# Will this change to a Trainium2 kernel pass its check?

The kernel runs 3 model parts in a row (falcon, hunyuan, whisper) on the 8 cores of one Trainium2 chip. It is written with Tile and Bass and kept as a source tree under src/, which a build step joins into one file. The check builds it, runs it in the instruction-level simulator with the race detector on, and compares the outputs with a reference. The source before the change passes.

## The change

~~~diff
--- a/src/common/layout.py
+++ b/src/common/layout.py
@@ -36,7 +36,7 @@
     wmod345=R0, p=R4, cpt=R4 + 4096, mix2=R4 + 7168, mix2T=R4 + 9984, q2=R4 + 12096, x2b=R4 + 13632, csq=R4 + 15744,
     qc=R5, cT=R5 + 3072, x2rows=R5 + 5184, rall=R5 + 8000, x2tok=R5 + 11072, cAll=R3,
     w_up=R1, part=R1 + 16896, w_down=R0, gate=R0 + 16896, hid=R0 + 22528,
-    t4=R4, o=R4 + 5632, xb=R4 + 7168, u3=R4 + 17856, recv=R2, outg=R2 + 16896,
+    t4=R4, o=R4 + 5632, xb=R4 + 7168, u3=R4 + 17856, recv0=R1 + 25344, outg0=R1 + 28160, recv=R2, outg=R2 + 16896,
 )
 EARLY = [(E1, R2 - 1568), (E2, E3)]
 HUNYUAN_KEPT = [(E3, SHARED[0])]
@@ -47,7 +47,7 @@
     xot=(1, 2), mxt=(3,), acc=(0, 1, 2),
     cacc=(0, 1), cs=(3, 4, 7, 3, 0, 1, 4, 7), css=(2,), ctp=(5,), cpv=(6,), m2t=(2,), coacc=(0, 1, 7),
     mean=(3,), var=(4,), gps=(6, 7, 6), bps=(5,), xps=(6, 7),
-    up=(0, 1, 2, 3, 4, 5), dn=(0, 1, 2, 3, 4, 0, 1, 2, 3, 4, 0, 1, 2, 3, 4, 0, 1, 0),
+    up=(0, 1, 2, 3, 4, 5), dn=(6, 7, 6, 0, 1, 2) + (0, 1) * 6,
 )
 WHISPER = dict(
     mem0=R2, mem1=R2 + 2560, mem2=R2 + 5120,
@@ -55,7 +55,7 @@
 )
 WHISPER_EARLY = [(E1, R2), (E2, E3), (R4 + 9280, R4 + 17856)]
 WHISPER_BESIDE = [(R3, E2), (R1 + 7680, R1 + 16896), (R5, R5 + 11072), (R4 + 17856, R0), (R0 + 31744, R5),
-                  (R1 + 25344, R3), (R0 + 16896, R0 + 22528)]
+                  (R0 + 16896, R0 + 22528), (R2 + 16896, R2 + 19712)]
 WHISPER_BEHIND = [(R1 + 16896, R1 + 25344), (R0 + 26368, R0 + 31744), (R0 + 12800, R0 + 16896), (R4, R4 + 9280),
                   (R2 + 12800, R2 + 16896), (R2 + 19712, R1)]
 WHISPER_KEPT = WHISPER_BESIDE + WHISPER_BEHIND
@@ -90,10 +90,11 @@
     ffn = _of(HUNYUAN, w_up=16896, part=8448, w_down=16896, gate=5632, hid=9216, t4=6336, xb=2112, u3=4608,
               recv=33792, cAll=16896, rall=3072, x2tok=2112)
     _apart("whisper's first weights beside hunyuan's ffn", ffn + HUNYUAN_KEPT + WHISPER_EARLY)
-    down = _of(HUNYUAN, part=8448, w_down=16896, hid=9216, t4=5632, o=2112, recv=33792, x2tok=2112)
+    down = _of(HUNYUAN, part=8448, w_down=16896, hid=9216, t4=5632, o=2112, recv0=5632, recv=16896, x2tok=2112)
+    down.append((R2 + 19712, R2 + 33792))
     down += _of(WHISPER, memT=7680)
     _apart("whisper's first stages beside hunyuan's down projection", down + HUNYUAN_KEPT + WHISPER_EARLY + WHISPER_BESIDE)
     late = _of(WHISPER, memT=7680, w_up=12800, w_down=12800, w_coO=2560, w_coC=1280)
-    outg = (HUNYUAN["outg"], HUNYUAN["outg"] + 2816)
+    outg = (HUNYUAN["outg0"], HUNYUAN["outg0"] + 2816)
     _apart("whisper's x beside its own tiles", late + WHISPER_KEPT + WHISPER_EARLY + [outg])
 
--- a/src/hunyuan/ffn.py
+++ b/src/hunyuan/ffn.py
@@ -63,7 +63,7 @@
             copy(nc, ACT, part[:, cols], d)
             if cols.stop == D:
                 how = dict(rearrange="R p (S n) -> S p R n", sizes={"n": SL})
-                k.exchange.broadcast(k.recv[tt][:], part[:], "down", **how)
+                k.exchange.broadcast(k.recv[tt][:], part[:], "down" if tt else "sent", **how)
         return out
     def tile(self, tt):
         with self.k.nc.named_scope(f"down_tile{tt}"):
@@ -79,7 +79,7 @@
             nc.vector.tensor_tensor(t4[:, 1, :], t4[:, 0, :], k.gsl[:], ALU.mult)
             nc.vector.tensor_tensor(o[:], t4[:, 1, :], k.x2tok[:, tt, :], ALU.add)
             if tt == 0:
-                k.outg[tt].share(k.exchange, o[:], "down")
+                k.outg[tt].share(k.exchange, o[:], "sent")
                 k.outg[tt].store(nc.sync, k.out[block(tt), :])
             else:
                 k.outg[tt].to_rank0(k.exchange, o[:], own=True, group="down")
--- a/src/hunyuan/plan.py
+++ b/src/hunyuan/plan.py
@@ -65,7 +65,9 @@
     k.rall = k.at("rall", [128, 8, OWN], F32)
     k.x2tok = k.at("x2tok", [128, NT, SL], BF)
     k.cAll = [k.at("cAll", [128, 8, KT, HALF], BF, plus=8448 * hf) for hf in range(2)]
-    k.exchange.open(Block([k.m345, *k.cAll, k.rall, k.x2tok], 7))
+    k.recv = [k.at("recv0", [128, 8, SL], BF)]
+    k.outg = [Rows(k.at("outg0", [128, 8, SL], BF))]
+    k.exchange.open(Block([k.m345, *k.cAll, k.rall, k.x2tok, k.recv[0], k.outg[0]], 9))
     k.x2T = k.xpT
     alloc_cross(k)
     q2 = [cq_group(k, 0)]
@@ -106,7 +108,7 @@
     turn_mix2(k, 8, KT)
     warm_pe(k, 1, 4)
     co_part(k, accs, 8, KT)
-def ffn_up(k, meanwhile, load_next):
+def ffn_up(k, down, meanwhile, load_next):
     nc = k.nc
     centre(k)
     meanwhile[0]()
@@ -129,10 +131,16 @@
     own_gate(k)
     load_next()
     up_first(k, {4: lambda: residual_rows(k)})
-    for ht in range(HT):
-        up_second(k, ht)
+    up_second(k, 0)
+    up_second(k, 1)
+    down.tile(0)
+    up_second(k, 2)
+    up_second(k, 3)
+    up_second(k, 4)
+    down.finish(0)
+    up_second(k, 5)
 def down_tiles(k):
-    k.recv = [k.at("recv", [128, 8, SL], BF, plus=2816 * i) for i in range(NT)]
-    k.outg = [Rows(k.at("outg", [128, 8, SL], BF, plus=2816 * i)) for i in range(NT)]
-    return [*k.recv, *k.outg]
+    k.recv += [k.at("recv", [128, 8, SL], BF, plus=2816 * i) for i in range(1, NT)]
+    k.outg += [Rows(k.at("outg", [128, 8, SL], BF, plus=2816 * i)) for i in range(1, NT)]
+    return [*k.recv[1:], *k.outg[1:]]
 
--- a/src/schedule.py
+++ b/src/schedule.py
@@ -24,12 +24,12 @@
     hunyuan.to_x1(h)
     hunyuan.to_x2(h, lambda: load_ahead(w))
     pieces = [lambda: turn_ahead(w, 0), lambda: [turn_ahead(w, f) for f in (1, 2)]]
-    hunyuan.ffn_up(h, pieces, load_next=lambda: load_whisper(w))
+    down = Down(h)
+    hunyuan.ffn_up(h, down, pieces, load_next=lambda: load_whisper(w))
     tiles = [*hunyuan.down_tiles(h), *whisper.receive_tiles(w)]
-    program.exchange.open(Block(tiles, 13 + 20))
+    program.exchange.open(Block(tiles, 11 + 20))
     whisper.take_rows(w, h.outg[0])
     whisper.start(w)
-    down = Down(h)
     whisper.to_x1(w, down)
     whisper.to_cross_mix(w, down)
     whisper.to_output(w)
--- a/src/whisper/plan.py
+++ b/src/whisper/plan.py
@@ -48,75 +48,71 @@
     k.bg = background(k)
     k.bg.units.update(down.units)
     run, warm = k.bg.run, lambda n, bank=4: keep_warm(k, n, bank)
-    down.tile(0)
     down.tile(1)
     k.lnA, out = feature_columns(k, k.rowsA, "lnA", "lnA", F32)
     out()
     qkv_bias(k)
-    down.finish(0)
     load_rest(k)
-    down.tile(2)
-    down.finish(1)
     more_constants(k)
-    down.tile(3)
     ln1_normalize(k)
-    run("D40 D41")
+    run("D20 D21")
     ln1_transpose(k)
-    run("D42")
+    run("D22")
     out = residual_columns(k)
     project_qkv(k, 0)
     project_qkv(k, 1)
     out()
-    down.finish(2)
+    down.finish(1)
     evacuate_qk(k)
     swap_c(k)
     project_qkv(k, 2)
     self_transposes(k)
-    run("k_bias K00")
+    run("D30")
     self_scores(k, 0)
     self_scores(k, 1)
     evacuate_v(k)
-    run("K01 D50")
+    run("D31 D32")
     self_softmax(k, 0)
     self_softmax(k, 1)
     self_mix_transpose(k, (0, 1))
     self_mix(k, (0, 1))
     gather_mixO(k)
-    run("D51 K10")
+    run("D40 D41")
+    down.finish(2)
     self_transposes_c(k)
-    run("D52")
+    run("D42")
     self_scores(k, 2)
-    run("K11 M0")
+    run("D50")
     self_softmax(k, 2)
-    run("K20")
+    run("D51")
     self_mix_transpose(k, (2,))
     self_mix(k, (2,))
     gather_mixC(k)
     row_tables(k)
     late_constants(k)
-    run("K21 T30 T31")
+    run("D52 k_bias K00 K01")
     down.finish(3)
     down.store(1, 2, 3)
-    run("own K30")
+    run("own K10")
     k.res1 = residual(k, k.xb, 4, 0, "res1")
-    o_projection(k, lambda: run("K31"), lambda: run("T40"))
+    o_projection(k, lambda: run("K11"), lambda: run("M0"))
 def to_cross_mix(k, down):
     bg, run, warm = k.bg, k.bg.run, lambda n, bank: keep_warm(k, n, bank)
-    run("norms T41")
+    run("norms K20")
     down.finish(4)
-    run("M2 K40")
+    run("K21 T30")
     fold_cq(k)
     down.finish(5)
     down.store(4, 5)
     bg.loads += late_weights(k)
-    run("K41 T50")
+    run("T31 T40")
     spread_cq(k)
-    run("T51")
+    run("K30 K31 M2")
     swap_k(k, 0, 4)
     down.settle()
-    run("v_bias K50")
+    run("T41 T50 T51")
     cross_q(k)
-    run("K51 M4", load=False)
+    run("K40 K41 K50 K51 M4 v_bias", load=False)
     swap_cq(k)
     cross_q_tiles(k)
     bg.settle()
~~~

## Review

The change moves recv0 and outg0 into another region, opens them earlier, and sends tile 0 under a group named "sent". How does ffn.py write, send and read part, recv and the dn banks?

~~~text
$ cat -n src/hunyuan/ffn.py | sed -n '1,80p'
1	from src.common.base import ALU, AXX, BF, ENG, F32, block
2	from src.common.evacuate import ACT, copy, gelu, hi_lo
3	from src.common.ordering import scoped
4	from src.common.tensor import accumulate
5	from src.common.topology import arms
6	from src.hunyuan.config import D, HALF, HT, KT, NT, SL
7	def alloc_ffn(k):
8	    k.hid = k.at("hid", [128, HT, NT, 128], BF)
9	    k.u3 = k.ring("u3", [128, 8, HALF], F32, 3)
10	    k.t4 = k.ring("t4", [128, 4, SL], F32, 2)
11	    k.o = k.ring("o", [128, SL], BF, NT)
12	@scoped
13	def prepare_up(k, k0, k1):
14	    nc = k.nc
15	    if k0 == 0:
16	        s3 = k.s3 = k.keep("s3", [128, KT, 2], BF)
17	        hi_lo(nc, s3[:, :, 0], s3[:, :, 1], k.modT[:, KT:2 * KT])
18	        k.bps = k.bank("bps", [128, HT, 2], F32)
19	        k.bup = k.keep("bup", [128, HT])
20	    for kt in range(k0, k1):
21	        w, s, last = k.wup.row(kt), k.s3[:, kt, :], kt == KT - 1
22	        accumulate(nc, [(k.bps[:, ht, :], w[:, block(ht)], s, ht == 0 and kt == 0, last) for ht in range(HT)])
23	        nc.vector.tensor_scalar(k.wup.row(kt), k.wup.row(kt), k.modT[:, 2 * KT + kt:2 * KT + kt + 1], None, ALU.mult)
24	    if k1 == KT:
25	        nc.vector.tensor_reduce(k.bup[:], k.bps[:], AXX, ALU.add)
26	        nc.vector.tensor_tensor(k.bup[:], k.bup[:], k.vecT[:, k.vcol["b_up"]:k.vcol["b_up"] + HT], ALU.add)
27	def up_matmul(k, up, hf, ht, kts=None):
28	    k.wup.stationary(k.nc, up[:], lambda kt: k.cAll[hf][:, :, kt, :], block(ht), kts)
29	def up_finish(k, up, hf, ht):
30	    nc = k.nc
31	    u = k.u3.next()
32	    nc.vector.tensor_tensor(u[:], up[:], k.rall[:, :, HALF * hf:HALF * hf + HALF], ALU.mult)
33	    dst = k.hid[:, ht, 3 * hf:3 * hf + 3, :].rearrange("p i (r j) -> p r i j", r=8)
34	    gelu(nc, dst, u[:].rearrange("p r (i j) -> p r i j", j=16), k.bup[:, ht:ht + 1])
35	@scoped
36	def up_first(k, meanwhile):
37	    ups = [k.bank("up", [128, 8, HALF], F32) for ht in range(HT)]
38	    for kt in range(KT):
39	        for ht in range(HT):
40	            up_matmul(k, ups[ht], 0, ht, [kt])
41	        if kt in meanwhile:
42	            meanwhile[kt]()
43	    for ht in range(HT):
44	        up_finish(k, ups[ht], 0, ht)
45	@scoped
46	def up_second(k, ht):
47	    up = k.bank("up", [128, 8, HALF], F32)
48	    up_matmul(k, up, 1, ht)
49	    up_finish(k, up, 1, ht)
50	class Down:
51	    def __init__(self, k):
52	        self.k, self.parts = k, {}
53	        self.units = {f"D{tt}{c}": (lambda tt=tt, c=c: self.chunk(tt, c)) for tt in range(NT) for c in range(3)}
54	    def chunk(self, tt, c):
55	        k, nc = self.k, self.k.nc
56	        if c == 0:
57	            at = ("part", 2816 * tt) if tt < 3 else ("recv", 2816 * (tt - 3))
58	            self.parts[tt] = k.at(at[0], [128, D], BF, "part", plus=at[1])
59	        part, cols = self.parts[tt], slice(512 * c, min(512 * c + 512, D))
60	        d = k.bank("dn", [128, 512], F32)[:, 0:cols.stop - cols.start]
61	        k.wdn.moving(nc, d, lambda ht: k.hid[:, ht, tt, :], cols)
62	        def out():
63	            copy(nc, ACT, part[:, cols], d)
64	            if cols.stop == D:
65	                how = dict(rearrange="R p (S n) -> S p R n", sizes={"n": SL})
66	                k.exchange.broadcast(k.recv[tt][:], part[:], "down", **how)
67	        return out
68	    def tile(self, tt):
69	        with self.k.nc.named_scope(f"down_tile{tt}"):
70	            for c in range(3):
71	                self.chunk(tt, c)()
72	    def finish(self, tt):
73	        k, nc = self.k, self.k.nc
74	        with nc.named_scope(f"down_finish{tt}"):
75	            r, o, t4 = k.recv[tt], k.o.next(), k.t4.next()
76	            nc.vector.tensor_tensor(t4[:], r[:, 0:4, :], r[:, 4:8, :], ALU.add)
77	            nc.vector.tensor_tensor(t4[:, 0:2, :], t4[:, 0:2, :], t4[:, 2:4, :], ALU.add)
78	            nc.vector.tensor_tensor(t4[:, 0, :], t4[:, 0, :], t4[:, 1, :], ALU.add)
79	            nc.vector.tensor_tensor(t4[:, 1, :], t4[:, 0, :], k.gsl[:], ALU.mult)
80	            nc.vector.tensor_tensor(o[:], t4[:, 1, :], k.x2tok[:, tt, :], ALU.add)
~~~

The change opens recv0 and outg0 in the earlier block. Which offsets, regions and banks does layout.py give all tiles?

~~~text
$ cat -n src/common/layout.py | sed -n '1,80p'
1	KB = 1024
2	END = 207 * KB + 512
3	SHARED = (209920, END)
4	FALCON = dict(
5	    w_up0=0, w_up1=16 * KB,
6	    x_late=0,
7	    h_in=16 * KB,
8	    w_o=32 * KB,
9	    mix_in=48 * KB,
10	    outbuf=32 * KB,
11	    own=76 * KB,
12	    h2=64 * KB,
13	    x2=80 * KB,
14	    mix_src=88 * KB,
15	    x=92 * KB, xn=100 * KB, h=108 * KB, w_qkv=124 * KB, v=148 * KB, ka=153 * KB, qa=161 * KB, pt=169 * KB,
16	    mix=181 * KB, junk=182 * KB,
17	    w_up2=92 * KB, w_up3=108 * KB, w_down1=124 * KB, w_down2=140 * KB, recv=156 * KB, part=168 * KB,
18	    rest=181 * KB,
19	)
20	FALCON_KEPT = [(189 * KB, SHARED[0])]
21	FALCON_BANKS = dict(acc=(0, 1), s0=(2,), s1=(3,), st=(4,), pv=(6, 7))
22	R4 = 0
23	R0 = R4 + 24640
24	R5 = R0 + 32768
25	E1 = R5 + 13824
26	R2 = E1 + 21440
27	R1 = R2 + 34144
28	R3 = R1 + 30976
29	E2 = R3 + 16896
30	E3 = E2 + 23904
31	HUNYUAN = dict(
32	    wmod01=R2, bm01r=R2 + 11264, wqkv=R2 + 16896, bqkvr=R2 + 28512, cond=R2 + 29568, hrows=R2 + 29920,
33	    bqkv=R2 - 1056, sq=R2 - 1568, ss=R2 - 1184, hT=R2, zn=R2 + 30048, wmod2=R3 + 9856, z=R3 + 5632,
34	    w_o=R1, w_cq=R0, w_co=R2, qT=R4, kT=R4 + 3072, V=R4 + 6144, pt=R4 + 8288, mix=R4 + 22112,
35	    memx=R3, wckv=R5 + 8192,
36	    wmod345=R0, p=R4, cpt=R4 + 4096, mix2=R4 + 7168, mix2T=R4 + 9984, q2=R4 + 12096, x2b=R4 + 13632, csq=R4 + 15744,
37	    qc=R5, cT=R5 + 3072, x2rows=R5 + 5184, rall=R5 + 8000, x2tok=R5 + 11072, cAll=R3,
38	    w_up=R1, part=R1 + 16896, w_down=R0, gate=R0 + 16896, hid=R0 + 22528,
39	    t4=R4, o=R4 + 5632, xb=R4 + 7168, u3=R4 + 17856, recv=R2, outg=R2 + 16896,
40	)
41	EARLY = [(E1, R2 - 1568), (E2, E3)]
42	HUNYUAN_KEPT = [(E3, SHARED[0])]
43	HUNYUAN_BANKS = dict(
44	    condT=(5,), modps=(6, 7, 3), b01ps=(5,), bqkvps=(6,), turnh=(4,), turnv=(0,),
45	    tp=(4, 5, 6, 7),
46	    se=(0, 1, 2, 0, 1, 5), s=(0, 1), st=(2, 4), row=(7,), pv=(6,),
47	    xot=(1, 2), mxt=(3,), acc=(0, 1, 2),
48	    cacc=(0, 1), cs=(3, 4, 7, 3, 0, 1, 4, 7), css=(2,), ctp=(5,), cpv=(6,), m2t=(2,), coacc=(0, 1, 7),
49	    mean=(3,), var=(4,), gps=(6, 7, 6), bps=(5,), xps=(6, 7),
50	    up=(0, 1, 2, 3, 4, 5), dn=(0, 1, 2, 3, 4, 0, 1, 2, 3, 4, 0, 1, 2, 3, 4, 0, 1, 0),
51	)
52	WHISPER = dict(
53	    mem0=R2, mem1=R2 + 2560, mem2=R2 + 5120,
54	    memT=R1, w_up=R0, w_down=R2, w_coO=R0 + 22528, w_coC=R0 + 25088,
55	)
56	WHISPER_EARLY = [(E1, R2), (E2, E3), (R4 + 9280, R4 + 17856)]
57	WHISPER_BESIDE = [(R3, E2), (R1 + 7680, R1 + 16896), (R5, R5 + 11072), (R4 + 17856, R0), (R0 + 31744, R5),
58	                  (R1 + 25344, R3), (R0 + 16896, R0 + 22528)]
59	WHISPER_BEHIND = [(R1 + 16896, R1 + 25344), (R0 + 26368, R0 + 31744), (R0 + 12800, R0 + 16896), (R4, R4 + 9280),
60	                  (R2 + 12800, R2 + 16896), (R2 + 19712, R1)]
61	WHISPER_KEPT = WHISPER_BESIDE + WHISPER_BEHIND
62	WHISPER_BANKS = dict(
63	    lnA=(5,), hT=(7, 5), b_qkv=(2,), xres=(3,), qk=(6,), v=(7,),
64	    qkT=(5,), qkcT=(7,), s=(6, 5, 7), sPT=(6,), smix=(5,),
65	    ahead=(2, 0, 1), memT=(0, 1), kv=(2, 3, 4), kv_late=(6, 7),
66	    x=(5, 6), gram=(7,),
67	    cqrows=(0,), cqgb=(5,), cq=(7,), cqT=(7,), cqcT=(5,),
68	    cs=(0, 3), PT=(0, 3, 1, 4), norm=(0,), co=(2,), coc=(5,),
69	    upgb=(4,), x2t=(7,), up=(0, 1, 2, 3, 4), dn=(7, 5, 0), ln3=(6,), red=(4,),
70	)
71	def _apart(what, spans):
72	    spans = sorted(spans)
73	    for (_, end), (start, _) in zip(spans, spans[1:]):
74	        assert end <= start, (what, end, start)
75	def _of(places, **sizes):
76	    return [(places[key], places[key] + size) for key, size in sizes.items()]
77	def check():
78	    for kept in (FALCON_KEPT, HUNYUAN_KEPT + EARLY, WHISPER_KEPT + WHISPER_EARLY):
79	        _apart("spans of a layer", kept + [SHARED])
80	    down = _of(FALCON, w_up0=32 * KB, outbuf=32 * KB, h2=12 * KB, own=3 * KB, x2=8 * KB, w_down1=32 * KB,
~~~

With the diff, layout lines 36 to 50 place recv0 and outg0 past part, and the dn banks 6 and 7 beside up banks 0 to 5. The diff also reorders the calls of whisper's plan.py. What are these calls before the change, up to the self softmax?

~~~text
$ cat -n src/whisper/plan.py | sed -n '1,80p'
1	from src.common.base import BF, F32, NC
2	from src.common.handover import Rows
3	from src.whisper.background import background, swap_k, swap_v
4	from src.whisper.config import CW, D, HF, NF, NK, T, TC
5	from src.whisper.context import core_registers, keep_warm
6	from src.whisper.cross_attn import (
7	    co_projection, cross_mix, cross_norm, cross_out, cross_q, cross_q_tiles, cross_qc_tile, cross_scores,
8	    cross_softmax, cross_spread, cross_transpose, fold_cq, gather_cmix, spread_cq, swap_cq,
9	)
10	from src.whisper.loads import late_weights, load_rest
11	from src.whisper.mlp import exchange_partials, final_residual, fold_up, gather_output, mlp, reduce_columns
12	from src.whisper.project import o_projection, residual, residual_columns
13	from src.whisper.self_attn import (
14	    gather_mixC, gather_mixO, evacuate_qk, evacuate_v, ln1_normalize, ln1_transpose, project_qkv, self_mix,
15	    self_mix_transpose, self_scores, self_softmax, self_transposes, self_transposes_c, swap_c,
16	)
17	from src.whisper.vectors import constants, feature_columns, late_constants, more_constants, qkv_bias, row_tables
18	def take_rows(k, rows):
19	    k.x = rows.view(D, tokens=slice(0, T))
20	def receive_tiles(k):
21	    k.qkc_in = k.keep("qkc_in", [T, 2, 32], BF)
22	    k.cqc = k.keep("cqc", [T, 64], BF)
23	    k.MO = k.keep("MO", [128, NC, T], BF)
24	    k.MC = k.keep("MC", [128, 2, T], BF)
25	    k.X1 = k.keep("X1", [128, NK, T], BF)
26	    k.kx = k.keep("kx", [128, HF], BF)
27	    k.kco = k.keep("kco", [128, HF], BF)
28	    k.kcr = k.keep("kcr", [128, HF], BF)
29	    k.vr = k.keep("vr", [128, NF, 192], BF)
30	    k.vo = k.keep("vo", [128, NF, 128], BF)
31	    k.CO = k.keep("CO", [128, NC, T], BF)
32	    k.CM = k.keep("CM", [64, NC, TC], BF)
33	    k.X2 = k.keep("X2", [128, NK, T], BF)
34	    k.ST1 = k.keep("ST1", [T, NC, 2])
35	    k.ST2 = k.keep("ST2", [T, NC, 2])
36	    k.Y3 = k.keep("Y3", [128, NK * T], BF)
37	    k.OUT = Rows(k.keep("OUT", [T, NC, CW], BF))
38	    shared = [
39	        k.qkc_in, k.cqc, k.MO, k.MC, k.X1, k.kx, k.kcr, k.vr, k.vo, k.CO, k.CM, k.X2, k.ST1, k.ST2, k.Y3, k.OUT,
40	    ]
41	    k.first += [t[:] for t in shared if t is not k.OUT]
42	    return shared
43	def start(k):
44	    k.nc.scalar.preload_act_table_set("natural_log_exp_and_others")
45	    core_registers(k)
46	    constants(k)
47	def to_x1(k, down):
48	    k.bg = background(k)
49	    k.bg.units.update(down.units)
50	    run, warm = k.bg.run, lambda n, bank=4: keep_warm(k, n, bank)
51	    down.tile(0)
52	    down.tile(1)
53	    k.lnA, out = feature_columns(k, k.rowsA, "lnA", "lnA", F32)
54	    out()
55	    qkv_bias(k)
56	    down.finish(0)
57	    load_rest(k)
58	    down.tile(2)
59	    down.finish(1)
60	    more_constants(k)
61	    down.tile(3)
62	    ln1_normalize(k)
63	    run("D40 D41")
64	    ln1_transpose(k)
65	    run("D42")
66	    out = residual_columns(k)
67	    project_qkv(k, 0)
68	    project_qkv(k, 1)
69	    out()
70	    down.finish(2)
71	    evacuate_qk(k)
72	    swap_c(k)
73	    project_qkv(k, 2)
74	    self_transposes(k)
75	    run("k_bias K00")
76	    self_scores(k, 0)
77	    self_scores(k, 1)
78	    evacuate_v(k)
79	    run("K01 D50")
80	    self_softmax(k, 0)
~~~

The diff runs the units in another order; whisper's plan.py takes them from background.py and, for the D units, from Down in ffn.py. What do the units K, M and T do there?

~~~text
$ cat -n src/whisper/background.py | sed -n '1,80p'
1	from src.common.base import ALU, BF, F32, block
2	from src.common.evacuate import ACT, DVE, copy, shift
3	from src.common.planner import Background
4	from src.whisper.config import HF, NF, NK
5	from src.whisper.frames import AHEAD, alloc_frames, turn_frames
6	from src.whisper.vectors import vector_units
7	def background(k):
8	    clash = lambda pending, name: pending[:1] == "T" and name[0] not in "TD" and pending[1] == name[1]
9	    return Background(k.stream, kv_units(k), clash, lambda: k.last)
10	def kv_units(k):
11	    nc = k.nc
12	    alloc_frames(k)
13	    k.kn = k.keep("kn", [128, 2 * HF], BF)
14	    k.vn = k.keep("vn", [128, NF, 320], BF)
15	    k.b_ckf = k.keep("b_ckf", [128, 3])
16	    k.kv = "kv"
17	    def transpose(f, half):
18	        def unit():
19	            pt = k.bank("memT", [128, 5, 128], BF)
20	            dst = turn_frames(k, f, half, pt)
21	            return lambda: copy(nc, (DVE, ACT)[half], dst, pt[:])
22	        return unit
23	    def k_heads(f, n):
24	        cell = {}
25	        dst, bias = k.kn[:, block(NF * n + f)], k.b_ckf[:, n : n + 1]
26	        cols = slice(192 * n, 192 * n + 128)
27	        def multiply(half):
28	            of_mem = lambda a: k.memT[f][:, a, :]
29	            k.last = k.w_ck.stationary(nc, cell["ps"][:], of_mem, cols, range(5 * half, 5 * half + 5))
30	        def first():
31	            cell["ps"] = k.bank(k.kv, [128, 128], F32)
32	            multiply(0)
33	        def second():
34	            multiply(1)
35	            ps = cell["ps"]
36	            return lambda: shift(nc, (DVE, ACT)[n], dst, ps[:], bias)
37	        def whole():
38	            first()
39	            return second()
40	        return first, second, whole
41	    def k_middle(f):
42	        def unit():
43	            ps = k.bank(k.kv, [128, 128], F32)
44	            for a in range(NK):
45	                for b in range(2):
46	                    nc.tensor.matmul(
47	                        ps[64 * b : 64 * b + 64, :], lhsT=k.w_ck.row(a)[:, 128:192], rhs=k.memT[f + b][:, a, :],
48	                        start=a == 0, stop=a == NK - 1,
49	                    )
50	            def out():
51	                for b in range(2):
52	                    half = slice(64 * b, 64 * b + 64)
53	                    shift(nc, ACT, k.kco[0:64, block(f + b)], ps[half, :], k.b_ckf[half, 2:3])
54	            return out
55	        return unit
56	    def v_block(f):
57	        cell = {}
58	        def first():
59	            cell["ps"] = ps = k.bank(k.kv, [128, 320], F32)
60	            k.last = k.w_cv.moving(nc, ps[:], lambda a: k.memT[f][:, a, :], ts=range(0, 5))
61	        def second():
62	            ps = cell["ps"]
63	            k.last = k.w_cv.moving(nc, ps[:], lambda a: k.memT[f][:, a, :], ts=range(5, NK))
64	            return lambda: nc.vector.tensor_tensor(out=k.vn[:, f, :], in0=ps[:], in1=k.b_cvb[:], op=ALU.add)
65	        return [first, second]
66	    k_bias, norms, own, v_bias = vector_units(k)
67	    units = dict(k_bias=k_bias, norms=norms, own=own, v_bias=v_bias)
68	    for f in range(NF):
69	        v = v_block(f)
70	        for n in range(2):
71	            if f >= AHEAD:
72	                units[f"T{f}{n}"] = transpose(f, n)
73	            for part, unit in zip(("a", "b", ""), k_heads(f, n)):
74	                units[f"K{f}{n}{part}"] = unit
75	            units[f"V{f}{n}"] = v[n]
76	        if f % 2 == 0:
77	            units[f"M{f}"] = k_middle(f)
78	    return units
79	def swap_k(k, lo, hi):
80	    at = block(lo, hi - lo)
~~~

Background.py line 9 passed k.stream, a clash test and lambda: k.last to a Background class from planner.py. How does its run order the units, evacuate their banks and issue loads?

~~~text
$ cat -n src/common/planner.py | sed -n '78,133p'
78	        )
79	        return o, eng, start
80	    def run(self):
81	        waits, users, avail, held = {}, {}, [], {}
82	        for o in self.ops:
83	            pending = [d for d in o.deps if d.end is None]
84	            for d in pending:
85	                users.setdefault(d, []).append(o)
86	            if pending:
87	                waits[o] = len(pending)
88	            else:
89	                avail.append(o)
90	        self.ops = []
91	        while avail:
92	            o, eng, start = self._pick(avail)
93	            avail.remove(o)
94	            for tag in o.opens:
95	                turn = self.turn[tag]
96	                held[o, tag], self.slots[tag][turn] = turn, None
97	                self.turn[tag] = (turn + 1) % len(self.slots[tag])
98	            cost, emit = o.ways[eng]
99	            o.engine, o.end = eng, start + cost
100	            self.clock[eng] = o.end
101	            self.log.append((start, o.end, eng, o.name))
102	            o.last = emit()
103	            if o.pace:
104	                wait_for(self.tc, o.last, o.pace.last, "pacing")
105	            for opener, tag in o.closes:
106	                assert (opener, tag) in held, f"planner: {o.name} closes {opener.name}, which holds no bank"
107	                self.slots[tag][held.pop((opener, tag))] = o.end + SEM_US
108	            for u in users.get(o, ()):
109	                waits[u] -= 1
110	                if not waits[u]:
111	                    del waits[u]
112	                    avail.append(u)
113	        assert not waits, "planner: unreachable ops, such as " + next(iter(waits)).name
114	def in_order(words, jobs):
115	    for word in words.split():
116	        jobs[word[0]](*map(int, word[1:]))
117	class Background:
118	    def __init__(self, stream, units, clash, mark):
119	        self.stream, self.units, self.clash, self.mark = stream, units, clash, mark
120	        self.evacuate, self.pending = None, ""
121	        self.loads = []
122	    def run(self, names, load=True):
123	        for name in names.split():
124	            assert not self.clash(self.pending, name), (self.pending, name)
125	            after = self.units.pop(name)()
126	            self.settle()
127	            self.evacuate, self.pending = after, name
128	            if self.loads and load:
129	                self.stream.behind([self.loads.pop(0)], self.mark())
130	    def settle(self):
131	        if self.evacuate:
132	            self.evacuate()
133	        self.evacuate, self.pending = None, ""
~~~

Background.run defers each evacuation, so T30, first in memT bank 0, stays unevacuated when fold_cq follows. Which bank does fold_cq take, and does it settle the background first?

~~~text
$ cat -n src/whisper/cross_attn.py | sed -n '8,62p'
8	def fold_cq(k):
9	    nc = k.nc
10	    rows = k.bank("cqrows", [2, CW], F32)
11	    k.w_cq.moving(nc, rows[:], lambda a: k.lnB[:, a, 0:2], last=False)
12	    k.last = nc.tensor.matmul(rows[:], lhsT=k.second[:], rhs=k.b_cq[:], start=False, stop=True)
13	    full = k.keep("cqrows", [2, CW])
14	    copy(nc, DVE, full[:], rows[:])
15	    k.cq_rows = k.keep("cqrows_hilo", [2, 2, CW], BF)
16	    hi_lo(nc, k.cq_rows[:, 0, :], k.cq_rows[:, 1, :], full[:])
17	    k.row_of = k.keep("row_of", [2, 2, T], BF)
18	    for n in range(2):
19	        nc.vector.tensor_copy(k.row_of[:, n, :], k.ident[0:2, n : n + 1].broadcast_to([2, T]))
20	def spread_cq(k):
21	    nc = k.nc
22	    ps = k.bank("cqgb", [T, 2, CW], F32)
23	    for n in range(2):
24	        chain(nc, ps[:, n, :], [(k.row_of[:, n, :], k.cq_rows[:, part, :]) for part in range(2)])
25	    k.cq_gb = k.keep("cq_gb", [T, 2, CW])
26	    copy(nc, ACT, k.cq_gb[:], ps[:])
27	def cross_q(k):
28	    nc = k.nc
29	    ps = k.bank("cq", [T, CW], F32)
30	    k.w_cq.moving(nc, ps[:], lambda a: k.X1[:, a, :])
31	    nmean, rstd = token_stats(k, k.ST1, "ln2")
32	    tmp = k.keep("cq_tmp", [T, CW])
33	    nc.vector.scalar_tensor_tensor(
34	        out=tmp[:], in0=k.cq_gb[:, 0, :], scalar=nmean, in1=ps[:], op0=ALU.mult, op1=ALU.add
35	    )
36	    k.cq = k.keep("cq", [T, CW], BF)
37	    nc.vector.scalar_tensor_tensor(
38	        out=k.cq[:], in0=tmp[:], scalar=rstd, in1=k.cq_gb[:, 1, :], op0=ALU.mult, op1=ALU.add
39	    )
40	def swap_cq(k):
41	    def moves(par):
42	        at = (128, 0)[par]
43	        return [(flip, [(k.cqc[:, 32 * par : 32 * par + 32], k.cq[:, at : at + 32])]) for flip in (1, 0)]
44	    k.exchange.pair(moves, "local")
45	def cross_q_tiles(k):
46	    nc = k.nc
47	    pt = k.bank("cqT", [128, T], BF)
48	    turn(nc, [(pt[:], k.cq[:, bass.ds(k.o_at, 128)])], k.ident)
49	    for h in range(2):
50	        p = slice(64 * h, 64 * h + 64)
51	        copy(nc, DVE, k.QA[p, NA * h : NA * h + NA], pt[p, 0:NA])
52	    for h in range(2):
53	        p = slice(64 * h, 64 * h + 64)
54	        copy(nc, DVE, k.QB[p, NB * h : NB * h + NB], pt[p, NA:T])
55	def cross_qc_tile(k):
56	    nc = k.nc
57	    ptc = k.bank("cqcT", [64, TC], F32)
58	    nc.tensor.matmul(
59	        ptc[:], lhsT=k.cqc[:], rhs=k.ident[:T, bass.ds(k.t_at, TC)], start=True, stop=True
60	    )
61	    copy(nc, DVE, k.QC[0:64, 2 * NB : 120], ptc[:])
62	def cross_scores(k, j):
~~~

Cross_attn.py line 10 takes cqrows, whose bank is 0 in layout.py line 67, and lines 8 to 19 settle no background. Which lines of docs tell what happens when a new tile overlaps one that is still used later?

~~~text
$ grep -rnE 'offset=|overlapping|still (in use|live|used)|deadlock|released? (by|when|after)|later use' docs
(library or docs, not printed)
~~~

The grep pointed to 02-tile.md lines 48 to 61 in docs. What follows when an older overlapping tile is read after a newer one was written?

~~~text
$ cat -n docs/trainium-docs/programming-models/02-tile.md | sed -n '44,68p'
(library or docs, not printed)
~~~

Which bank T30 takes: background.py line 19 draws it from memT, whose banks are 0 and 1 in turn. Does any other line of src/ draw a bank from the memT, dn or cqrows keys?

~~~text
$ grep -rnE 'bank\([^)]*"(memT|dn|cqrows|ahead)"|bg\.settle|\.settle\(\)|bank\(k\.kv' src
src/hunyuan/ffn.py:60:        d = k.bank("dn", [128, 512], F32)[:, 0:cols.stop - cols.start]
src/whisper/cross_attn.py:10:    rows = k.bank("cqrows", [2, CW], F32)
src/whisper/mlp.py:27:    dn = [k.bank("dn", [128, n, T], F32) for n in (5, 3, 2)]
src/whisper/frames.py:22:        ps = k.bank("ahead", [128, 5, 128], BF)
src/whisper/plan.py:116:    down.settle()
src/whisper/plan.py:122:    bg.settle()
src/whisper/plan.py:127:    bg.settle()
src/whisper/plan.py:134:        bg.settle()
src/whisper/vectors.py:73:        ps = k.bank(k.kv, [128, 3], F32)
src/whisper/vectors.py:83:        ps = k.bank(k.kv, [80, 2, 7], F32)
src/whisper/vectors.py:92:        ps = k.bank(k.kv, [128, 320], F32)
src/whisper/background.py:19:            pt = k.bank("memT", [128, 5, 128], BF)
src/whisper/background.py:31:            cell["ps"] = k.bank(k.kv, [128, 128], F32)
src/whisper/background.py:43:            ps = k.bank(k.kv, [128, 128], F32)
src/whisper/background.py:59:            cell["ps"] = ps = k.bank(k.kv, [128, 320], F32)
src/common/planner.py:126:            self.settle()
~~~

The last lines showed that memT's banks are drawn in src/ at background.py line 19, so T30 takes bank 0, the bank of cqrows. For tiles placed with offset=, 02-tile.md has the first write of a new tile wait for the last use of those written before it on the same bytes. Open: does the scheduler keep emission order, and does swap_k send M2's unevacuated kco? Does the changed kernel build and run?

## Verdict

1. The change sends down tile 0 during ffn_up, places recv0 and outg0 at R1 + 25344 and R1 + 28160, and reorders whisper's background units.
2. Memory: part ends at R1 + 16896 + 8448 = R1 + 25344, where recv0 begins; outg0 ends at R1 + 28160 + 2816 = R3. No overlap with part. The release of the old tenant w_o was not read.
3. Down order: D22's deferred broadcast leaves at D30, before finish(2), D32's at D40, before finish(3).
4. Main risk: Background.run defers an evacuation to the next unit. Before, K40 was pending at fold_cq, in a kv bank. Now run("K21 T30") leaves T30 pending in memT bank 0. fold_cq writes cqrows, also bank 0 (layout.py 67), without a settle. That matmul waits for T30's DVE copy, emitted only in run("T31 T40"), behind fold_cq's DVE copy of cqrows. With engines in emission order this is a cycle. Whether the scheduler keeps that order was not read; likely it does.
5. Open: M2 is pending at swap_k(k, 0, 4), where T51 was before. If the build orders step 4, kco is likely read unwritten there.
6. The cycle likely stops the build first.

Forecast: deadlock.

## The check

~~~text
tile_stack_falcon_hunyuan_whisper.py: 52 modules, 3563 lines
E   concourse.bass_interp.DeadlockException: Deadlock detected!
E   Tile cqrows_838_16742 (needed by I-16743, InstMatmult from src/common/tensor.py:3) is waiting for a slot of tag 'offset=0 bytes=2048 bufs=1 align_bytes=32' of pool 'banks' (bufs=1); all of that tag's slots are held by memT_837_16735.
E   If the tiles on a line above must be live at the same time, raise bufs= for their tag or give some of them another tag.
E   If tiles on the same bytes must be live at the same time, give one of them other bytes, for example with offset= or a larger ring window.
Core 0 deadlocked waiting for tile slot cqrows_838_16742 (space=PSUM, bytes=262144, tag=Some("offset=0 bytes=2048 bufs=1 align_bytes=32_banks_98")) in I-16743
(cores stuck: [0]; every core's waits and its program are in check.log)
1 failed
~~~

## Finding the cause

The build stopped with cqrows waiting for the bank that memT_837 holds, the tile of T30, whose copy was still deferred at fold_cq. The remaining lines of background.py are to show what swap_k sends: does it read the kco block that M2 leaves pending at swap_k(k, 0, 4)?

~~~text
$ cat -n src/whisper/background.py | sed -n '77,94p'
77	            units[f"M{f}"] = k_middle(f)
78	    return units
79	def swap_k(k, lo, hi):
80	    at = block(lo, hi - lo)
81	    def moves(par):
82	        other = (1 - par) * NF
83	        return [
84	            (1, [(k.kx[:, at], k.kn[:, block(other + lo, hi - lo)]), (k.kcr[0:64, at], k.kco[0:64, at])])
85	        ]
86	    k.exchange.pair(moves, "local")
87	def swap_v(k, lo, hi):
88	    tiles = range(lo, hi)
89	    def moves(par):
90	        own, other = (0, 192) if par == 0 else (192, 0)
91	        to_sibling = [(k.vr[:, f, 0:128], k.vn[:, f, other : other + 128]) for f in tiles]
92	        to_sibling += [(k.vr[:, f, 128:192], k.vn[:, f, 128:192]) for f in tiles]
93	        return [(1, to_sibling), (0, [(k.vo[:, f, :], k.vn[:, f, own : own + 128]) for f in tiles])]
94	    k.exchange.pair(moves, "local")
~~~

In whisper's plan.py as changed, which units stand before fold_cq, spread_cq, swap_k and cross_q, and which one is pending at each?

~~~text
$ cat -n src/whisper/plan.py | sed -n '47,125p'
47	def to_x1(k, down):
48	    k.bg = background(k)
49	    k.bg.units.update(down.units)
50	    run, warm = k.bg.run, lambda n, bank=4: keep_warm(k, n, bank)
51	    down.tile(1)
52	    k.lnA, out = feature_columns(k, k.rowsA, "lnA", "lnA", F32)
53	    out()
54	    qkv_bias(k)
55	    load_rest(k)
56	    more_constants(k)
57	    ln1_normalize(k)
58	    run("D20 D21")
59	    ln1_transpose(k)
60	    run("D22")
61	    out = residual_columns(k)
62	    project_qkv(k, 0)
63	    project_qkv(k, 1)
64	    out()
65	    down.finish(1)
66	    evacuate_qk(k)
67	    swap_c(k)
68	    project_qkv(k, 2)
69	    self_transposes(k)
70	    run("D30")
71	    self_scores(k, 0)
72	    self_scores(k, 1)
73	    evacuate_v(k)
74	    run("D31 D32")
75	    self_softmax(k, 0)
76	    self_softmax(k, 1)
77	    self_mix_transpose(k, (0, 1))
78	    self_mix(k, (0, 1))
79	    gather_mixO(k)
80	    run("D40 D41")
81	    down.finish(2)
82	    self_transposes_c(k)
83	    run("D42")
84	    self_scores(k, 2)
85	    run("D50")
86	    self_softmax(k, 2)
87	    run("D51")
88	    self_mix_transpose(k, (2,))
89	    self_mix(k, (2,))
90	    gather_mixC(k)
91	    row_tables(k)
92	    late_constants(k)
93	    run("D52 k_bias K00 K01")
94	    down.finish(3)
95	    down.store(1, 2, 3)
96	    run("own K10")
97	    k.res1 = residual(k, k.xb, 4, 0, "res1")
98	    o_projection(k, lambda: run("K11"), lambda: run("M0"))
99	def to_cross_mix(k, down):
100	    bg, run, warm = k.bg, k.bg.run, lambda n, bank: keep_warm(k, n, bank)
101	    run("norms K20")
102	    down.finish(4)
103	    run("K21 T30")
104	    fold_cq(k)
105	    down.finish(5)
106	    down.store(4, 5)
107	    bg.loads += late_weights(k)
108	    run("T31 T40")
109	    spread_cq(k)
110	    run("K30 K31 M2")
111	    swap_k(k, 0, 4)
112	    down.settle()
113	    run("T41 T50 T51")
114	    cross_q(k)
115	    run("K40 K41 K50 K51 M4 v_bias", load=False)
116	    swap_cq(k)
117	    cross_q_tiles(k)
118	    bg.settle()
119	    swap_k(k, 4, 6)
120	    k.kv = "kv_late"
121	    k.res2 = residual(k, k.x1f, 5, 2, "res2", more=6)
122	    run("V00 V01 V10 V11")
123	    bg.settle()
124	    swap_v(k, 0, 2)
125	    cross_scores(k, 0)
~~~

In vectors.py, what do own, norms and v_bias allocate and evacuate at once, and which banks and tiles do they use?

~~~text
$ cat -n src/whisper/vectors.py | sed -n '68,96p'
68	def own_columns(k, m):
69	    return bass.ds(k.col0 + m, CW // 2, 2)
70	def vector_units(k):
71	    nc = k.nc
72	    def k_bias():
73	        ps = k.bank(k.kv, [128, 3], F32)
74	        for n in range(2):
75	            to_column(nc, ps[:, n : n + 1], k.b_ck[:, 192 * n : 192 * n + 128], k.ones)
76	        for lo in (0, 64):
77	            to_column(nc, ps[lo : lo + 64, 2:3], k.b_ck[:, 128:192], k.ones)
78	        return lambda: copy(nc, DVE, k.b_ckf[:], ps[:])
79	    def norms():
80	        k.lnB, out = feature_columns(k, k.rowsB, "lnB", k.kv, BF)
81	        return out
82	    def own():
83	        ps = k.bank(k.kv, [80, 2, 7], F32)
84	        for m in range(2):
85	            nc.tensor.matmul(
86	                ps[:, m, 0:4], lhsT=k.rowsB[:, own_columns(k, m)], rhs=k.ident[:4, :4], start=True, stop=True
87	            )
88	            nc.tensor.matmul(ps[:, m, 4:7], lhsT=k.rowsO[:, m::2], rhs=k.ident[:3, :3], start=True, stop=True)
89	        k.own = k.keep("own", [80, 2, 7])
90	        return lambda: copy(nc, DVE, k.own[:], ps[:])
91	    def v_bias():
92	        ps = k.bank(k.kv, [128, 320], F32)
93	        spread_row(nc, ps[:], k.ones, k.b_cv[:])
94	        k.b_cvb = k.keep("b_cv_bc", [128, 320], BF)
95	        return lambda: copy(nc, ACT, k.b_cvb[:], ps[:])
96	    return k_bias, norms, own, v_bias
~~~

Background.py line 84 showed that swap_k sends kco, and plan.py lines 103 to 111 showed T30 pending at fold_cq and M2 pending at swap_k(k, 0, 4). Vectors.py lines 72 to 95 give k_bias, norms, own and v_bias the key k.kv for their banks. Does the kernel pass when no unit is pending on bank 0 or kco at these two places?

The message names cqrows_838 waiting for the bank held by memT_837. Background.run evacuates a unit at the next unit, so run("K21 T30"), changed line 103 of whisper/plan.py, leaves T30's memT tile uncopied in bank 0. fold_cq (cross_attn.py line 10) then takes bank 0 for cqrows; its matmul waits for T30's copy, emitted only by run("T31 T40") at line 108. With T30 first, K21 is pending instead, in a kv bank (2, 3 or 4). The same deferral harms line 110: M2 is left pending, and swap_k(k, 0, 4) sends kco blocks 2 and 3 (background.py line 84) before M2's shift writes them. Moving T41 before swap_k evacuates M2.

~~~diff
--- a/src/whisper/plan.py
+++ b/src/whisper/plan.py
@@ -100,17 +100,17 @@
     bg, run, warm = k.bg, k.bg.run, lambda n, bank: keep_warm(k, n, bank)
     run("norms K20")
     down.finish(4)
-    run("K21 T30")
+    run("T30 K21")
     fold_cq(k)
     down.finish(5)
     down.store(4, 5)
     bg.loads += late_weights(k)
     run("T31 T40")
     spread_cq(k)
-    run("K30 K31 M2")
+    run("K30 K31 M2 T41")
     swap_k(k, 0, 4)
     down.settle()
-    run("T41 T50 T51")
+    run("T50 T51")
     cross_q(k)
     run("K40 K41 K50 K51 M4 v_bias", load=False)
     swap_cq(k)
~~~

The build likely no longer stops at cqrows, because bank 0 is free of T30 when fold_cq takes it, and swap_k likely sends a written kco. The check likely passes; the early collective's arrivals remain the part whose lines were read least.

~~~text
tile_stack_falcon_hunyuan_whisper.py: 52 modules, 3563 lines
Relative error of output 0 in the simulator: 4.741e-03
Relative error of output 1 in the simulator: 5.486e-03
Relative error of output 2 in the simulator: 7.070e-03
1 passed
~~~

The fix was run again with one part left out at a time (lines of the changed kernel):
- src/whisper/plan.py:103: needed; without it: E   concourse.bass_interp.DeadlockException: Deadlock detected!
- src/whisper/plan.py:110: needed; without it: E   concourse.bass_interp.WorkerFailure: Worker process crashed during simulation: 1 (exit code 1), 2 (exit code 1), 4 (exit code 1), 6 (exit code 1), 7 (exit code 1)
- src/whisper/plan.py:113: needed; without it: E   KeyError: 'T41'

## Why

In src/whisper/plan.py the change puts run("K21 T30") before fold_cq. Background.run in src/common/planner.py defers T30's copy to the next unit, T31, so its memT tile still holds bank 0 when fold_cq writes cqrows there, and the copy is emitted behind fold_cq. The build stopped with cqrows_838 waiting for memT_837; with both edits the check passed, and leaving out the edit of line 103 alone brought a deadlock back. M2, pending at swap_k(k, 0, 4), leaves kco blocks 2 and 3, which swap_k sends, unwritten. Leaving out line 110 crashed workers, but then T41 is issued nowhere either, so the runs do not isolate M2. In these runs the build deadlocked with T30 pending in bank 0 at fold_cq; the source before and the version that passed had a K unit pending there, in a kv bank.

Read before the verdict: src/hunyuan/ffn.py:1-80, src/common/layout.py:1-80, src/whisper/plan.py:1-80, src/whisper/background.py:1-80, src/common/planner.py:78-133, src/whisper/cross_attn.py:8-62, docs/trainium-docs/programming-models/02-tile.md:44-68.
